# Will this change to a Trainium2 kernel pass its check?

The kernel runs 3 model parts in a row (retnet, hunyuan, clip) on the 8 cores of one Trainium2 chip. It is written with Tile and Bass and kept as a source tree under src/, which a build step joins into one file. The check builds it, runs it in the instruction-level simulator with the race detector on, and compares the outputs with a reference. The source before the change passes.

## The change

~~~diff
--- a/src/common/memory.py
+++ b/src/common/memory.py
@@ -6,14 +6,13 @@
         AREAS[name if "." in name else f"{layer}.{name}"] = at, size
         at += size
 place("retnet", 512, keep=20960)
-place("retnet", 21504, w_o=16384, w_up=16384, landing=49152, small=2112, sends=5728, xts=24672, proj=56320, gap=8192, attn=12288)
+place("retnet", 21504, w_o=16384, w_up=16384, landing=49152, small=2112, sends=5728, xts=24672, proj=56320, cycle=8192, attn=12288)
 place("retnet", "retnet.landing", own_rows=1344, ga8=704, xown=22528, xr=16384, cs=3072, gap=3072, zero=1024, squares=1024)
-place("retnet", "retnet.landing", orecv=24576, opart=12288, osum=4096, cycle=8192)
 place("retnet", "retnet.landing", part=24576, rows=24576)
 place("retnet", "retnet.xts", xT=12288, xall=12384)
 place("retnet", "retnet.xts", w_down=12288)
 place("retnet", "retnet.proj", **{"hunyuan.w_mod01": 11264}, x1=4096)
-place("retnet", 159360, recv=24576, tail=24704)
+place("retnet", 160512, recv=24576, tail=24704)
 place("retnet", "retnet.sends", y=3072)
 place("hunyuan", "retnet.keep", w_o_a=16896, own=4096)
 place("hunyuan", "retnet.w_o", heads=8288, w_ck=2976, memx=4096, m2=512, hT=16896)
@@ -51,10 +50,10 @@
 place("clip", "clip.tokens_bc", w_o=7680)
 STAGES = {
     "retnet start": """
-        fixed r.keep r.w_o r.w_up r.own_rows r.ga8 r.xown r.xr r.cs r.gap r.zero r.squares r.xT r.xall r.proj r.attn""",
-    "retnet attention": "fixed r.keep r.w_o r.w_up r.orecv r.opart r.osum r.small r.sends r.w_down r.xall r.proj r.cycle r.attn",
+        fixed r.keep r.w_o r.w_up r.own_rows r.ga8 r.xown r.xr r.cs r.gap r.zero r.squares r.xT r.xall r.proj r.cycle r.attn""",
+    "retnet attention": "fixed r.keep r.w_o r.w_up r.landing r.small r.sends r.w_down r.xall r.proj r.cycle r.attn",
     "retnet ffn": """
-        fixed r.keep r.w_o r.w_up r.orecv r.opart r.osum r.small r.sends r.w_down r.x1 r.recv r.tail
+        fixed r.keep r.w_o r.w_up r.landing r.small r.sends r.w_down r.x1 r.recv r.tail
         h.w_mod01 h.w_qkv h.w_cv h.early h.m01 h.vectors""",
     "retnet rows": """
         fixed r.keep r.part r.rows r.small r.y r.w_down r.x1 r.recv r.tail
@@ -90,11 +89,11 @@
 BANKS = {
     "retnet": {
         "v_ps": "076000", "g_ps": "543226", "qk_ps": "212613", "st_ps": "27175724", "mix_ps": "045341", "mixT_ps": "534660",
-        "o_ps": "272714145757616171717602", "x1_ps": "353232", "u_ps": "454545", "hidT_ps": "111113", "d_ps": "02670270" + 3 * "0267" + "6734",
+        "o_ps": "175767", "x1_ps": "532323", "u_ps": "454545", "hidT_ps": "111113", "d_ps": "0270" + 4 * "0267" + "6734",
         "sum_ps": "7",
     },
     "hunyuan": {
-        "cond": "4", "mod": "602", "heads": "7", "tp": "012", "qk": "34", "vv": "56", "tq": "7", "first_max": "013501351701",
+        "cond": "4", "mod": "604", "heads": "7", "tp": "012", "qk": "34", "vv": "56", "tq": "7", "first_max": "013501351701",
         "s": "017010101017017017", "st": "24", "pv": "6", "memT": "62", "kT": "6", "vectors": "0",
         "own": "12", "mixT": "3", "acc": "012", "cq": "01", "css": "2", "cs": "34730147", "ctp": "5", "cpv": "6", "m2T": "2",
         "co": "017", "mean": "3", "gate": "56", "var": "4", "bup": "7", "up": "012345", "x2": "67", "dn": "012345",
--- a/src/hunyuan/layer.py
+++ b/src/hunyuan/layer.py
@@ -31,7 +31,7 @@
     "gain": text_gain, "share": text_share,
     "o": lambda L, i: o_group(L, 4 * i),
     "cq": cq_group, "bco": add_b_co, "cn": cq_norm, "cs": cross_scores, "cT": cross_turn, "cv": cross_values,
-    "load": load_cross, "mT": turn_mix2, "co": co_part,
+    "load": load_cross, "sg": split_gate, "mT": turn_mix2, "co": co_part,
 }
 def early_exchanges(L):
     L.m2 = L.tile("m2", [128, 8, KT])
@@ -89,8 +89,6 @@
     centre(L)
     for i, (k0, k1) in enumerate(((0, 3), (3, KT))):
         L.block.broadcast(L.cAll[0][:, :, k0:k1, :], L.cT[:, 0, k0:k1, :], f"c{i}", repeat="R p m t -> S p R m t")
-    finish_mod(L, 3, 3)
-    split_gate(L)
     for g in (0, 4, 8):
         gate_rows(L, g)
     deviation(L)
--- a/src/hunyuan/loads.py
+++ b/src/hunyuan/loads.py
@@ -66,12 +66,12 @@
 def load_attention(L):
     L.wo = square(L, "w_o", *3 * (L.areas["w_o_a"],), *3 * (L.areas["w_o_b"],), inner=KT)
     L.wcq = square(L, "w_cq", *6 * (L.areas["w_cq"],))
+    L.wm345, mod = plan_wmod(L, "mod345_", 33 * 128, 33 * 128, L.areas["w_mod345"], pieces=3)
     o, cq = L.wo.loads("w_o"), L.wcq.loads("w_cq")
-    L.stream.later(o[:3] + cq[:3] + o[3:] + cq[3:])
+    L.stream.later(o[:3] + cq[:3] + o[3:] + mod + cq[3:])
 def load_cross(L):
-    L.wm345, mod = plan_wmod(L, "mod345_", 33 * 128, 33 * 128, L.areas["w_mod345"], pieces=3)
     L.wco = square(L, "w_co", *3 * (L.areas["w_co_a"],), *3 * (L.areas["w_co_b"],))
-    L.stream.later(mod + L.wco.loads("w_co"), seen=L.Vall)
+    L.stream.later(L.wco.loads("w_co"), seen=L.Vall)
 def load_ffn(L):
     L.wup = Tiled(L.ins["w_up"], standing("w_up", *4 * (L.areas["w_up"],)), per=3)
     L.wdn = Tiled(L.ins["w_down"], standing("w_down", *3 * (L.areas["w_down"],)), per=2)
--- a/src/hunyuan/plan.py
+++ b/src/hunyuan/plan.py
@@ -1,14 +1,14 @@
 ORDER_HEADS = """
-D Y3 t01 s2 a2 q0 Y4 s3 z0 n0 a3 q1 Y5 stores t23 z1 n1 h q2 k0 s4 part2 mod2 z2 n2 a4 q3 t4 k1 s5 z3 a5 q4 k2 n3 open z4 t5 n4
+D s2 t01 a2 q0 Y4 s3 z0 n0 a3 q1 Y5 stores t23 z1 n1 h q2 k0 s4 part2 mod2 z2 n2 a4 q3 t4 k1 s5 z3 a5 q4 k2 n3 open z4 t5 n4
 q5 z5 k3 v5 n5 b5 own e000 e001 k4 m5 e002 e100 memT0 memT1 k5 memC0 e101 e010 e011 e012 memC1
 """
 ORDER_ATTENTION = """
 R0 e102 e110 E00 e111 e112 E01 M200 kv00 R1 E02 M201 M202 E10 M210 M211 kv01 V00 E11 M212 E12 V01 V02 R2 M300 M301 E20 M302
 V10 M310 E21 M311 V11 M312 kv10 E22 V12 X0 R3 kz0 V20 E30 kv11 vec V21 E31 kz1 V22 E32 kn0 kn1 V30 V31 V32 X1
 """
-ORDER_OUTPUT = "km0 km1 gain share f21 base w72 mix0 load mix1 o0 o1 o2"
+ORDER_OUTPUT = "km0 km1 gain share f21 base w73 mod w73 mix0 load w72 mix1 o0 o1 o2"
 ORDER_CROSS = """
-cq0 bco cq1 cn0 cq2 cn1 cs0 cq3 cn2 cs1 cT0 cs2 mod cv0 cn3 cT1 cs3 w32 cv1 cT2 w22 mT0 cv2 cT3
-co0 cv3 mT1 co1 mT2 w41 co2
+cq0 bco cq1 cn0 cq2 cn1 cs0 cq3 cn2 cs1 cT0 cs2 w22 cv0 cn3 cT1 cs3 w32 cv1 cT2 w22 mT0 cv2 cT3
+co0 cv3 mT1 f33 co1 sg mT2 w41 co2
 """
 
--- a/src/retnet/attn.py
+++ b/src/retnet/attn.py
@@ -1,5 +1,5 @@
 from src.common.matmul import product, turn
-from src.common.names import ACT, ALU, BF, P
+from src.common.names import ACT, ALU, BF, P, rows, slots
 from src.common.norm import row_moments, rsqrt_pow
 from src.retnet.config import DV, NB, NE
 def scores(L, b):
@@ -43,4 +43,6 @@
     return out
 def turn_mix(L, b):
     L.mixT[b] = turn_rows(L, L.mixg[b], "mixT")
+def share_mix(L, b):
+    L.mix_block.broadcast(slots(L.mr[b][:]), rows(L.mixT[b][:]), f"mix{b}")
 
--- a/src/retnet/config.py
+++ b/src/retnet/config.py
@@ -15,7 +15,7 @@
         "w_k": (None, EVERY),
         "w_v": (None, EVERY),
         "w_g": (None, EVERY),
-        "w_o": (EVERY, None),
+        "w_o": (None, EVERY),
         "w_up": (None, EVERY),
         "w_down": (EVERY, None),
         "g_m": (EVERY,),
@@ -25,20 +25,19 @@
 LATER = NB - len(FIRST)
 LATER_W = LATER * (NJ * P + 2)
 EARLY = (0, 1)
-SENT, X1_SENT = "sent", "x1_sent"
-OPARTS = 3
+SENT = "sent"
 AREA_OF = {
     "own_rows": "own_rows", "ga8": "ga8", "xown": "xown", "xr": "xr", "cos_rows": "cs", "sin_rows": "cs", "gap": "gap",
-    "zero": "zero", "squares": "squares", "orecv": "orecv", "rows": "rows", "xT": "xT", "xall": "xall", "cosT": "proj",
+    "zero": "zero", "squares": "squares", "mr": "landing", "rows": "rows", "xT": "xT", "xall": "xall", "cosT": "proj",
     "sinT": "proj", "qk": "attn", "V": "attn", "recv": "recv", "x1r_late": "tail", "x1_late": "x1", "ys": "y", "": "keep",
 }
 ROTATING = {
     **{f"rope{i}": ("proj", 1) for i in range(4)}, "pT": ("cycle", 2), "mixg": ("cycle", 2), "sg": ("cycle", 3),
     **{name: ("small", 2) for name in ("bn", "mv", "ve", "negm", "rstd", "shift", "x1b", "ss2", "mse2", "rs2")},
-    "x1junk": ("small", 1), "mixT": ("sends", 2), "x1s": ("sends", NB), "hid": ("tail", 2), "hidT": ("tail", 2),
-    "opart": ("opart", OPARTS), "osum": ("osum", 1), "part": ("part", NB), "total": ("tail", 1),
+    "x1junk": ("small", 1), "mixT": ("sends", 4), "x1s": ("sends", 3), "hid": ("tail", 2), "hidT": ("tail", 2),
+    "part": ("part", NB), "total": ("tail", 1),
 }
-TILES = "qk_ps v_ps g_ps qk V sg st_ps pT mix_ps ln mixg mixT opart orecv x1 x1b x1s x1r rs2 u_ps hid hidT part recv rows"
+TILES = "qk_ps v_ps g_ps qk V sg st_ps pT mix_ps ln mixg mixT mr o_ps x1 x1b x1s x1r rs2 u_ps hid hidT part recv rows"
 class Layer(Stages):
     def __init__(self, program, ins, out):
         super().__init__(program, "retnet", ins, out, AREA_OF, ROTATING, ("w_o", "w_up", "w_down"))
--- a/src/retnet/ffn.py
+++ b/src/retnet/ffn.py
@@ -1,9 +1,8 @@
 from src.common.handover import rows_to_all, store
-from src.common.matmul import product
+from src.common.matmul import add_up, product
 from src.common.names import ACT, ALU, BF, CORES, P
 from src.retnet.attn import turn_rows
-from src.retnet.config import D, DV, EARLY, KD, NB, NJ, SENT, X1_SENT
-from src.retnet.sums import partial_sums, sum_on_dve, sum_on_pe, to_owners
+from src.retnet.config import CW, D, DV, KD, NB, NE, NJ, SENT
 def up_proj(L, b):
     L.u_ps[b] = L.bank("u_ps", [P, DV])
     x1 = lambda c, j: L.x1r[b][:, c, j * P:(j + 1) * P].bitcast(BF)
@@ -16,14 +15,28 @@
     L.hidT[b] = turn_rows(L, L.hid[b], "hidT")
 def down_proj(L, b):
     L.part[b] = L.scratch("part", [P, D], BF)
-    partial_sums(L, "d_ps", L.part[b], L.hidT[b], L.wdn)
-    to_owners(L.ffn_block, L.recv[b], L.part[b], f"part{b}", SENT)
+    for g in range(D // DV):
+        cols = slice(g * DV, (g + 1) * DV)
+        ps = L.bank("d_ps", [P, DV])
+        product(L.nc, ps[:], [(L.hidT[b][:, j, :], L.wdn.row(j)[:, cols]) for j in range(NE)], beside=L.beside)
+        L.nc.scalar.copy(L.part[b][:, cols], ps[:])
+    to_owners = dict(rearrange="R p (S n) -> S p R n", sizes={"n": CW})
+    L.ffn_block.broadcast(L.recv[b][:], L.part[b][:], f"part{b}", read=SENT, **to_owners)
 def parts_sent(L):
     L.ffn_block.wait_reads(SENT, NB, L.part.values())
-    L.ffn_block.wait_reads(X1_SENT, NB - len(EARLY), [L.x1s[b] for b in range(len(EARLY), NB)])
 def add_parts(L, b):
-    total = sum_on_dve(L, "total", L.recv[b]) if b < NB - 3 else sum_on_pe(L, "sum_ps", L.recv[b])
-    L.nc.vector.tensor_tensor(out=L.ys[:, b, :], in0=total, in1=L.x1[b][:], op=ALU.add)
+    nc, r = L.nc, L.recv[b]
+    if b < NB - 2:
+        t = L.scratch("total", [P, CORES // 2, CW])
+        nc.vector.tensor_tensor(out=t[:], in0=r[:, 0:4, :], in1=r[:, 4:8, :], op=ALU.add)
+        nc.vector.tensor_tensor(out=t[:, 0:2, :], in0=t[:, 0:2, :], in1=t[:, 2:4, :], op=ALU.add)
+        nc.vector.tensor_tensor(out=t[:, 0, :], in0=t[:, 0, :], in1=t[:, 1, :], op=ALU.add)
+        total = t[:, 0, :]
+    else:
+        ps = L.bank("sum_ps", [P, CW])
+        add_up(nc, ps[:], L.ident, [r[:, i, :] for i in range(CORES)])
+        total = ps[:]
+    nc.vector.tensor_tensor(out=L.ys[:, b, :], in0=total, in1=L.x1[b][:], op=ALU.add)
 def hand_rows(L, b):
     rows_to_all(L.rows_block, L.rows[b], L.ys[:, b, :], f"row{b}", read=SENT)
 def rows_sent(L):
--- a/src/retnet/layer.py
+++ b/src/retnet/layer.py
@@ -2,11 +2,11 @@
 from src.common.names import BF, CORES, P, U16
 from src.common.order import chain, run_words
 from src.common.weights import Tiled, standing
-from src.retnet.attn import fade_scores, norm_gate, norm_stats, scores, turn_mix, values
-from src.retnet.config import CW, EARLY, Layer, NB, NE, NJ, OPARTS, SENT, X1_SENT
+from src.retnet.attn import fade_scores, norm_gate, norm_stats, scores, share_mix, turn_mix, values
+from src.retnet.config import CW, EARLY, H, Layer, NB, NE, NJ, SENT
 from src.retnet.ffn import add_parts, down_proj, gelu, hand_rows, turn_hid, up_proj
 from src.retnet.loads import load_weights, start_tiles
-from src.retnet.out import oparts_sent, out_proj, residual, second_rms, send_x1
+from src.retnet.out import out_proj, residual, second_rms, send_x1
 from src.retnet.plan import ORDER_ATTN, ORDER_LAST_MIX
 from src.retnet.proj import evac_g, evac_v, g_proj, qk_quarter, rope, v_proj
 from src.retnet.startup import startup
@@ -15,12 +15,13 @@
     "f": later_factors, "W": load_weights,
     **{f"q{q}": qk_quarter(n) for n, q in enumerate("abcd")}, "qk": chain(*map(qk_quarter, range(4))), "v": v_proj,
     "g": g_proj, "rope": rope, "V": evac_v, "G": evac_g, "s": scores, "fade": fade_scores, "pv": values,
-    "ln": norm_stats, "gate": norm_gate, "M": turn_mix, "P": out_proj, "r": residual, "X": send_x1,
+    "ln": norm_stats, "gate": norm_gate, "M": chain(turn_mix, share_mix), "T": turn_mix, "m": share_mix,
+    "o": out_proj, "r": residual, "O": chain(out_proj, residual), "X": send_x1,
     "N": second_rms, "U": chain(up_proj, gelu), "t": turn_hid, "D": down_proj, "Y": chain(add_parts, hand_rows),
 }
 def start(program, ins, out):
     L = Layer(program, ins, out)
-    L.wo = Tiled(ins["w_o"], standing("wo", *NE * (L.areas["w_o"],)), per=1, inner=NE)
+    L.wo = Tiled(ins["w_o"], standing("wo", L.areas["w_o"]), inner=NE)
     L.wup = Tiled(ins["w_up"], standing("wup", L.areas["w_up"]), inner=NJ)
     setup_gap(L)
     start_tiles(L)
@@ -38,9 +39,9 @@
     return [L.x1r[b] for b in blocks]
 def attention(L):
     for b in range(NB):
-        L.orecv[b] = L.tile("orecv", [P, CORES, CW], BF)
-    landing = [*L.orecv.values(), *x1_landing(L, "x1r", EARLY)]
-    L.mix_block = L.exchange.open(landing, numbered(mix=NB, mixr=NB, x1_=len(EARLY)) + [X1_SENT], stream="mix")
+        L.mr[b] = L.tile("mr", [P, H, NE, P], BF)
+    landing = [*L.mr.values(), *x1_landing(L, "x1r", EARLY)]
+    L.mix_block = L.exchange.open(landing, numbered(mix=NB, x1_=len(EARLY)), stream="mix")
     run_words(L, ORDER_ATTN, STEPS)
 def last_mix(L):
     run_words(L, ORDER_LAST_MIX, STEPS)
@@ -49,12 +50,10 @@
     for b in range(NB):
         L.recv[b] = L.tile("recv", [P, CORES, CW], BF)
     landing = [*x1_landing(L, "x1r_late", later), *L.recv.values(), *landing]
-    slots = [f"x1_{b}" for b in later] + numbered(part=NB) + [SENT, X1_SENT] + slots
+    slots = [f"x1_{b}" for b in later] + numbered(part=NB) + [SENT] + slots
     L.ffn_block = L.exchange.open(landing, slots, stream="ffn")
+    share_mix(L, NB - 1)
 def open_rows(L, landing, slots):
-    for b in range(NB - OPARTS, NB):
-        oparts_sent(L, b)
-    L.mix_block.wait_reads(X1_SENT, len(EARLY), [L.x1s[b] for b in EARLY])
     L.ys = L.tile("ys", [P, NB, CW], BF)
     for b in range(NB):
         L.rows[b] = L.tile("rows", [P, CORES, CW], BF)
--- a/src/retnet/out.py
+++ b/src/retnet/out.py
@@ -1,26 +1,19 @@
-from src.common.matmul import turn
-from src.common.names import ALU, AX, BF, F32, P, U16
+from src.common.matmul import product, turn
+from src.common.names import ACT, ALU, AX, BF, F32, P, U16
 from src.common.norm import mean_square, rsqrt_pow
-from src.retnet.config import CW, D, EARLY, EPS_RMS, NJ, OPARTS, X1_SENT
-from src.retnet.sums import partial_sums, sum_on_dve, to_owners
+from src.retnet.config import CW, D, EARLY, EPS_RMS, H, NE, NJ
 def out_proj(L, b):
-    if b >= OPARTS:
-        oparts_sent(L, b - OPARTS)
-    L.opart[b] = L.scratch("opart", [P, D], BF)
-    partial_sums(L, "o_ps", L.opart[b], L.mixT[b], L.wo)
-    to_owners(L.mix_block, L.orecv[b], L.opart[b], f"mix{b}", f"mixr{b}")
-def oparts_sent(L, b):
-    L.mix_block.wait_reads(f"mixr{b}", 1, [L.opart[b]])
+    L.o_ps[b] = L.bank("o_ps", [P, CW])
+    product(L.nc, L.o_ps[b][:], [(L.mr[b][:, h, j, :], L.wo.row(h * NE + j)) for h in range(H) for j in range(NE)])
 def residual(L, b):
     nc = L.nc
-    total = sum_on_dve(L, "osum", L.orecv[b])
     L.x1b[b] = L.scratch("x1b", [P, CW], BF)
-    nc.vector.tensor_tensor(out=L.x1b[b][:], in0=total, in1=L.xs[:, b, :], op=ALU.add)
+    nc.vector.tensor_tensor(out=L.x1b[b][:], in0=L.o_ps[b][:], in1=L.xs[:, b, :], op=ALU.add)
     L.x1[b] = L.tile("x1" if b in EARLY else "x1_late", [P, CW])
-    nc.vector.tensor_tensor(out=L.x1[b][:], in0=total, in1=L.xs[:, b, :], op=ALU.add)
+    nc.vector.tensor_tensor(out=L.x1[b][:], in0=L.o_ps[b][:], in1=L.xs[:, b, :], op=ALU.add)
     L.x1s[b] = L.scratch("x1s", [P, NJ * P + 2], U16)
-    junk, total = L.scratch("x1junk", [P, CW], BF), L.x1s[b][:, NJ * P:].bitcast(F32)
-    nc.vector.tensor_tensor_reduce(junk[:], L.x1[b][:], L.x1[b][:], 1.0, 0.0, ALU.mult, ALU.add, accum_out=total)
+    junk = L.scratch("x1junk", [P, CW], BF)
+    nc.scalar.activation(junk[:], L.x1[b][:], ACT.Square, accum_out=L.x1s[b][:, NJ * P:].bitcast(F32))
 def send_x1(L, b):
     nc = L.nc
     ps = L.bank("x1_ps", [P, NJ, P], BF)
@@ -30,7 +23,7 @@
         in1=L.gmT.unsqueeze(2).to_broadcast([P, NJ, P]), op=ALU.mult,
     )
     block = L.mix_block if b in EARLY else L.ffn_block
-    block.broadcast(L.x1r[b][:], L.x1s[b][:], f"x1_{b}", read=X1_SENT)
+    block.broadcast(L.x1r[b][:], L.x1s[b][:], f"x1_{b}")
 def second_rms(L, b):
     nc = L.nc
     ss, mse, L.rs2[b] = (L.scratch(n, [P, 1]) for n in ("ss2", "mse2", "rs2"))
--- a/src/retnet/plan.py
+++ b/src/retnet/plan.py
@@ -7,13 +7,12 @@
 """
 ORDER_ATTN = """
 W0 V0 G0 V1 G1 V2 G2 rope0 qa1 qb1 s0 fade0 qc1 pv0 ln0 qd1 rope1 gate0
-qa2 qb2 qc2 M0 s1 fade1 qd2 pv1 ln1 rope2 gate1 qk3 M1 s2 fade2 f0 rope3
-P0 pv2 ln2 gate2 v3 V3 s3 fade3 P1 M2 g3 G3 pv3 ln3 gate3
-qa4 qb4 qc4 M3 qd4 rope4 P2 r0 v4 V4 s4 fade4 X0 g4 G4 pv4 ln4 r1
-P3 gate4 qk5 M4 rope5 X1 v5 V5 s5 fade5 r2 P4 g5 G5 r3
+qa2 qb2 qc2 M0 s1 fade1 qd2 pv1 ln1 rope2 gate1 qk3 T1 s2 fade2 f0 rope3
+v3 V3 pv2 ln2 gate2 m1 s3 fade3 g3 G3 M2 pv3 ln3 gate3
+qa4 qb4 qc4 M3 qd4 rope4 v4 V4 s4 fade4 g4 G4 pv4 ln4
+qk5 gate4 M4 rope5 O0 v5 V5 X0 O1 s5 fade5 g5 G5 X1
 """
-ORDER_LAST_MIX = "pv5 ln5 N0 gate5 U0 M5"
-FFN_FIRST, FFN_SECOND, FFN_THIRD = "X2 X3 P5", "N1 U1 r4 X4 t0 D0", "t1 r5"
-FFN_FOURTH, FFN_FIFTH = "X5 N2 U2", "N3 Y0 U3 t2 D2 N4 Y1 t3 U4"
-FFN_SIXTH, FFN_LAST = "D3 t4 N5", "Y2 U5 D4 t5"
+ORDER_LAST_MIX = "pv5 ln5 o2 gate5 r2 T5"
+FFN_FIRST, FFN_SECOND, FFN_THIRD = "O3 X2 N0 U0 X3", ("O4 t0 N1 U1", "X4 O5"), "t1 N2 U2 D1 t2 N3 Y0 U3 D2 t3 N4 Y1"
+FFN_LAST = ("U4", "D3 t4 N5 Y2"), ("U5", "D4 t5 Y3")
 
--- a/src/retnet/sums.py
+++ /dev/null
@@ -1,22 +0,0 @@
-from src.common.matmul import add_up, product
-from src.common.names import ALU, CORES, P
-from src.retnet.config import CW, D, DV, NE
-def partial_sums(L, bank, part, lhsT, w):
-    for g in range(D // DV):
-        cols = slice(g * DV, (g + 1) * DV)
-        ps = L.bank(bank, [P, DV])
-        product(L.nc, ps[:], [(lhsT[:, j, :], w.row(j)[:, cols]) for j in range(NE)], beside=L.beside)
-        L.nc.scalar.copy(part[:, cols], ps[:])
-def to_owners(block, recv, part, slot, read):
-    block.broadcast(recv[:], part[:], slot, read=read, rearrange="R p (S n) -> S p R n", sizes={"n": CW})
-def sum_on_dve(L, scratch, r):
-    nc, t = L.nc, L.scratch(scratch, [P, CORES // 2, CW])
-    nc.vector.tensor_tensor(out=t[:], in0=r[:, 0:4, :], in1=r[:, 4:8, :], op=ALU.add)
-    nc.vector.tensor_tensor(out=t[:, 0:2, :], in0=t[:, 0:2, :], in1=t[:, 2:4, :], op=ALU.add)
-    nc.vector.tensor_tensor(out=t[:, 0, :], in0=t[:, 0, :], in1=t[:, 1, :], op=ALU.add)
-    return t[:, 0, :]
-def sum_on_pe(L, bank, r):
-    ps = L.bank(bank, [P, CW])
-    add_up(L.nc, ps[:], L.ident, [r[:, i, :] for i in range(CORES)])
-    return ps[:]
-
--- a/src/schedule.py
+++ b/src/schedule.py
@@ -13,7 +13,7 @@
 from src.hunyuan.mod import finish_mod01, matmuls_mod01, mod01_tiles, mod2_sent, natural_log, share_mod01, silu_cond
 from src.hunyuan.qkv import alloc_heads, ln_apply, ln_stats
 from src.retnet.ffn import parts_sent, rows_sent, store_rows
-from src.retnet.plan import FFN_FIFTH, FFN_FIRST, FFN_FOURTH, FFN_LAST, FFN_SECOND, FFN_SIXTH, FFN_THIRD
+from src.retnet.plan import FFN_FIRST, FFN_LAST, FFN_SECOND, FFN_THIRD
 def run(program, ins, outs):
     with program.tc.manual_schedule():
         program.consts.make()
@@ -33,28 +33,29 @@
     mod01_tiles(h)
     retnet.open_ffn(r, [h.m01], ["m01"])
     retnet.feed_forward(r, FFN_FIRST)
-    silu_cond(h)
-    retnet.feed_forward(r, FFN_SECOND)
     hunyuan_loads.prefetch_qkv(h, [r.x1r[b] for b in (2, 3, 3)])
-    retnet.feed_forward(r, FFN_THIRD)
+    for i, order in enumerate(FFN_SECOND):
+        retnet.feed_forward(r, order)
+        if i == 0:
+            silu_cond(h)
     retnet.open_rows(r, *hunyuan.early_exchanges(h))
     h.rows_block = r.rows_block
+    alloc_heads(h)
     r.beside = matmuls_mod01(h)
-    retnet.feed_forward(r, "D1")
+    retnet.feed_forward(r, "X5 D0")
     share_mod01(h, r.ffn_block, r.beside)
+    hunyuan_loads.prefetch_text(h, r.x1r[5])
     r.beside = ()
-    retnet.feed_forward(r, FFN_FOURTH)
-    hunyuan_loads.prefetch_text(h, r.x1r[5])
-    alloc_heads(h)
-    retnet.feed_forward(r, FFN_FIFTH)
+    retnet.feed_forward(r, FFN_THIRD)
     hunyuan.prepare(h)
     h.x = [rows(r.rows[b][:]) for b in sorted(r.rows)]
     finish_mod01(h)
     h.neghalf = r.neghalf
-    for tt, order in enumerate((FFN_SIXTH, FFN_LAST)):
+    for tt, (up, down) in enumerate(FFN_LAST):
+        retnet.feed_forward(r, up)
         ln_stats(h, tt)
         ln_apply(h, tt)
-        retnet.feed_forward(r, order)
+        retnet.feed_forward(r, down)
     natural_log(h)
     for b in (0, 1, 2):
         store_rows(r, b)
~~~

## Review

The change moves RetNet's output projection from partial sums to a broadcast of mixT, shifts memory areas, drops several read waits and reorders plans. What does src/common/memory.py place around these areas, and which stages list them together?

~~~text
$ cat -n src/common/memory.py | sed -n '1,80p'
1	END = 212832
2	AREAS = {"fixed": (0, 512)}
3	def place(layer, on, **sizes):
4	    at = AREAS[on][0] if isinstance(on, str) else on
5	    for name, size in sizes.items():
6	        AREAS[name if "." in name else f"{layer}.{name}"] = at, size
7	        at += size
8	place("retnet", 512, keep=20960)
9	place("retnet", 21504, w_o=16384, w_up=16384, landing=49152, small=2112, sends=5728, xts=24672, proj=56320, gap=8192, attn=12288)
10	place("retnet", "retnet.landing", own_rows=1344, ga8=704, xown=22528, xr=16384, cs=3072, gap=3072, zero=1024, squares=1024)
11	place("retnet", "retnet.landing", orecv=24576, opart=12288, osum=4096, cycle=8192)
12	place("retnet", "retnet.landing", part=24576, rows=24576)
13	place("retnet", "retnet.xts", xT=12288, xall=12384)
14	place("retnet", "retnet.xts", w_down=12288)
15	place("retnet", "retnet.proj", **{"hunyuan.w_mod01": 11264}, x1=4096)
16	place("retnet", 159360, recv=24576, tail=24704)
17	place("retnet", "retnet.sends", y=3072)
18	place("hunyuan", "retnet.keep", w_o_a=16896, own=4096)
19	place("hunyuan", "retnet.w_o", heads=8288, w_ck=2976, memx=4096, m2=512, hT=16896)
20	place("hunyuan", "retnet.w_o", gathered=16896, part=5632)
21	place("hunyuan", "hunyuan.part", w_o_b=14080, spare=1792)
22	place("hunyuan", "hunyuan.w_mod01", xn=11264)
23	place("hunyuan", "retnet.rows", x=24576)
24	place("hunyuan", "retnet.xall", w_qkv=11616)
25	place("hunyuan", "retnet.small", work=24640, middle=16896, text=13824, kept_a=32800, kept_b=18464, vectors=2784)
26	place("hunyuan", "hunyuan.work", lead=8288, pt=13824, mix=2112)
27	place("hunyuan", "retnet.w_down", w_mod2=8288)
28	place("hunyuan", "hunyuan.work", cross=24640)
29	place("hunyuan", "hunyuan.work", t4=2816, gap_t4=4352, xb=10688, u3=4608)
30	place("hunyuan", "hunyuan.text", gap_xn=2240, memT=4096, w_cv=3392, early=1920, m01=1024)
31	place("hunyuan", "hunyuan.text", second1=5184, second2=5888, gap_tok=640, x2tok=2112)
32	place("hunyuan", "retnet.landing", w_cq=30976, w_co_a=16896)
33	place("hunyuan", "hunyuan.middle", w_co_b=14080)
34	place("hunyuan", "hunyuan.w_o_a", w_up=16896)
35	place("hunyuan", "hunyuan.middle", w_mod345=16896)
36	place("hunyuan", "hunyuan.w_cq", w_down=16896, gate=5632, hid=9216, recv=16896)
37	place("hunyuan", "hunyuan.gate", part_b=5632)
38	place("hunyuan", 8192, part_c=5632, gsl2=704)
39	place("clip", "hunyuan.own", tokens_a=2816, **{"hunyuan.o_a": 1280})
40	place("clip", "hunyuan.recv", xn=5120)
41	place("clip", "hunyuan.w_up", late=15744, **{"hunyuan.o_b": 1152})
42	place("clip", "hunyuan.gathered", h0=6400, hid=6400, x=3200)
43	place("clip", "hunyuan.part", hm=6400, mix=2048, own=5120, temp=512)
44	place("clip", "hunyuan.spare", cols=1792)
45	place("clip", "hunyuan.w_down", w_up=25600, w_down=25600, gap_t4=768, smask=10240, probs=11008, other=7680)
46	place("clip", 135168, w_o_first=7680, pt=4096, recv=9600)
47	place("clip", "clip.recv", xn_a=2560)
48	place("clip", "clip.w_o_first", y=7680)
49	place("clip", "clip.tokens_a", ln=2816)
50	place("clip", "hunyuan.kept_a", w_qkv=20480, masks=2560, rows=960, tokens_bc=7680, yall=15360, ha=6400)
51	place("clip", "clip.tokens_bc", w_o=7680)
52	STAGES = {
53	    "retnet start": """
54	        fixed r.keep r.w_o r.w_up r.own_rows r.ga8 r.xown r.xr r.cs r.gap r.zero r.squares r.xT r.xall r.proj r.attn""",
55	    "retnet attention": "fixed r.keep r.w_o r.w_up r.orecv r.opart r.osum r.small r.sends r.w_down r.xall r.proj r.cycle r.attn",
56	    "retnet ffn": """
57	        fixed r.keep r.w_o r.w_up r.orecv r.opart r.osum r.small r.sends r.w_down r.x1 r.recv r.tail
58	        h.w_mod01 h.w_qkv h.w_cv h.early h.m01 h.vectors""",
59	    "retnet rows": """
60	        fixed r.keep r.part r.rows r.small r.y r.w_down r.x1 r.recv r.tail
61	        h.m01 h.xn h.w_qkv h.heads h.w_ck h.memx h.m2 h.w_cv h.hT h.early h.vectors""",
62	    "hunyuan heads": """
63	        fixed h.hT h.own h.heads h.w_ck h.memx h.m2 h.m01 h.xn h.x h.w_qkv h.memT h.early h.w_mod2 h.w_cv h.kept_a h.kept_b h.vectors""",
64	    "hunyuan attention": """
65	        fixed h.w_o_a h.own h.heads h.w_ck h.memx h.m2 h.m01 h.w_o_b h.pt h.mix h.w_co_b h.memT h.w_cv h.kept_a h.kept_b h.vectors""",
66	    "hunyuan cross": "fixed h.w_o_a h.w_o_b h.w_cq h.w_co_a h.w_co_b h.cross h.second1 h.second2 h.x2tok h.kept_a h.kept_b h.vectors h.gathered",
67	    "hunyuan up": """
68	        fixed h.w_up h.gathered h.part h.w_down h.gate h.hid h.recv h.t4 h.xb h.u3 h.second2 h.x2tok h.kept_b h.vectors
69	        h.o_a c.xn_a
70	        c.tokens_a c.w_qkv c.masks c.rows c.tokens_bc c.cols c.other c.w_o_first""",
71	    "hunyuan down": """
72	        fixed h.part_c h.gsl2 h.o_a h.o_b h.part h.w_down h.part_b h.hid h.recv h.t4 h.x2tok h.kept_b h.vectors
73	        c.h0 c.hid c.x c.mix c.own c.temp c.smask c.probs c.pt c.xn_a
74	        c.tokens_a c.w_qkv c.masks c.rows c.tokens_bc c.cols c.other c.w_o_first""",
75	    "clip start": """
76	        fixed h.o_a h.o_b c.xn c.tokens_a c.h0 c.hid c.x c.hm c.mix c.own c.cols c.other c.w_o_first c.w_qkv c.masks c.rows
77	        c.tokens_bc c.yall c.ha""",
78	    "clip": """
79	        fixed h.o_a h.o_b c.late c.ln c.h0 c.hid c.x c.hm c.mix c.own c.cols c.w_up c.w_down c.other c.smask c.pt c.probs
80	        c.y c.recv c.temp c.w_qkv c.masks c.rows c.w_o c.yall c.ha""",
~~~

The page shows the places before the change; the diff fills the landing area with mr tiles and moves recv plus tail up by 1152 bytes. Open hazards: sends overwritten while read (mixT four slots, x1s three), w_mod345 placed early. Where are broadcast, wait_reads and open defined?

~~~text
$ grep -rnE 'def (broadcast|wait_reads|open|scratch|tile|bank|stage|later|standing|loads|reuse)\b|^class |wait_reads|\.exchange\b' src
src/retnet/config.py:42:class Layer(Stages):
src/retnet/startup.py:9:class Start:
src/retnet/layer.py:1:from src.common.exchange import numbered
src/retnet/layer.py:29:    block = L.exchange.open_first([L.xall], "xT")
src/retnet/layer.py:43:    L.mix_block = L.exchange.open(landing, numbered(mix=NB, mixr=NB, x1_=len(EARLY)) + [X1_SENT], stream="mix")
src/retnet/layer.py:53:    L.ffn_block = L.exchange.open(landing, slots, stream="ffn")
src/retnet/layer.py:57:    L.mix_block.wait_reads(X1_SENT, len(EARLY), [L.x1s[b] for b in EARLY])
src/retnet/layer.py:61:    L.rows_block = L.exchange.open([*L.rows.values(), *landing], numbered(row=NB) + [SENT] + slots, stream="rows")
src/retnet/ffn.py:22:    L.ffn_block.wait_reads(SENT, NB, L.part.values())
src/retnet/ffn.py:23:    L.ffn_block.wait_reads(X1_SENT, NB - len(EARLY), [L.x1s[b] for b in range(len(EARLY), NB)])
src/retnet/ffn.py:30:    L.rows_block.wait_reads(SENT, NB, [L.ys])
src/retnet/out.py:13:    L.mix_block.wait_reads(f"mixr{b}", 1, [L.opart[b]])
src/hunyuan/config.py:43:class Layer(Stages):
src/hunyuan/layer.py:1:from src.common.exchange import numbered
src/hunyuan/layer.py:46:    L.block = L.first = L.exchange.open(landing, ["m345", "own", "k", "v", "mix0", "mix1"], reads=1, stream="ffn")
src/hunyuan/layer.py:81:    L.block = L.exchange.open([*L.cAll, L.rall, L.x2tok], numbered(c=3) + ["rall", "x2"])
src/hunyuan/layer.py:110:    L.block = L.exchange.open([*L.recv, *landing], numbered(part=NT, sent=HALVES) + slots, reads=NT, stream="last")
src/hunyuan/mod.py:62:    L.rows_block.wait_reads("m2_read", 1, [L.part2])
src/hunyuan/ffn.py:109:    L.block.wait_reads(f"sent{half}", n, [L.part[tt] for tt in range(half * n, half * n + n)])
src/schedule.py:31:        program.exchange.close()
src/common/handover.py:30:class LeftOver:
src/common/arena.py:9:class Arena:
src/common/arena.py:18:    def bank(self, name, shape, dtype, b):
src/common/arena.py:21:class Banks:
src/common/arena.py:28:class GivenBanks(Banks):
src/common/arena.py:34:class Ring:
src/common/arena.py:43:class Area:
src/common/arena.py:53:    def tile(self, name, shape, dtype, at=None):
src/common/stream.py:5:class Load:
src/common/stream.py:12:class Gate:
src/common/stream.py:14:class Stream:
src/common/stream.py:62:    def later(self, plan, seen=None, behind=None):
src/common/weights.py:4:def standing(name, *places):
src/common/weights.py:9:class Tiled:
src/common/weights.py:29:    def loads(self, key):
src/common/exchange.py:6:class Exchange:
src/common/exchange.py:12:    def open(self, landing, slots, reads=0, settle=True, **how):
src/common/exchange.py:31:class Block:
src/common/exchange.py:37:    def broadcast(self, dst, src, slot, read=None, **pattern):
src/common/exchange.py:43:    def wait_reads(self, slot, count, sources):
(62 lines in all)
~~~

The grep placed open, broadcast and wait_reads in src/common/exchange.py at lines 12, 37 and 43. What does a broadcast without a read name do about its source tile being overwritten, and what does open require of its landing tiles and slots?

~~~text
$ cat -n src/common/exchange.py | sed -n '1,70p'
1	from contextlib import ExitStack
2	from src.common.arms import ARMS, Me, popcount
3	from src.common.names import CHIP, CORES, ENG
4	def numbered(**counts):
5	    return [f"{name}{i}" for name, n in counts.items() for i in range(n)]
6	class Exchange:
7	    RING = 44
8	    def __init__(self, tc):
9	        self.tc, self.block, self.unsettled = tc, None, []
10	    def open_first(self, landing, slot):
11	        return self.open(landing, numbered(unused=self.RING - 1) + [slot])
12	    def open(self, landing, slots, reads=0, settle=True, **how):
13	        self.close(settle)
14	        stack = ExitStack()
15	        assert len(slots) + reads <= self.RING, "the ring is too small"
16	        landing = [t[:] for t in landing]
17	        cc = stack.enter_context(self.tc.collective(replica_groups=CHIP, shared_outs=landing, sems=len(slots) + reads, **how))
18	        self.block = Block(self.tc, cc, stack, slots)
19	        return self.block
20	    def close(self, settle=True):
21	        if self.block is not None:
22	            self.unsettled.append(self.block)
23	            if settle:
24	                self.settle()
25	            self.block.stack.close()
26	            self.block = None
27	    def settle(self):
28	        for block in self.unsettled:
29	            block.settle(0)
30	        self.unsettled = []
31	class Block:
32	    def __init__(self, tc, cc, stack, slots):
33	        self.tc, self.cc, self.stack = tc, cc, stack
34	        self.slot = dict(zip(slots, cc.sems))
35	        self.reads = list(cc.sems[len(slots):])
36	        self.reading = []
37	    def broadcast(self, dst, src, slot, read=None, **pattern):
38	        cc, pattern = self.cc, pattern or {"repeat": "R p f -> S p R f"}
39	        local = None if read is None else self.slot[read]
40	        inc = cc.remote_dma_broadcast_einops(dst, src, remote_sem=self.slot[slot], local_sem=local, **pattern)
41	        cc.wait_inc(self.slot[slot], inc, acquire=[dst])
42	        return cc.last_trigger
43	    def wait_reads(self, slot, count, sources):
44	        inc = count * self.tc.nc.gpsimd.remote_dma_broadcast_local_sem_inc
45	        self.cc.wait_inc(self.slot[slot], inc, acquire_for_writing=[t[:] for t in sources], block_collective=True)
46	    def send(self, slot, build, mask, sources, landing, increments, receivers=range(CORES)):
47	        self.settle(len(self.reads) - 1)
48	        arrived, read = self.slot[slot], self.reads[0]
49	        self.reads.append(self.reads.pop(0))
50	        for arm in self.tc.SwitchCoreId([ENG.Pool], n=ARMS):
51	            me = Me(arm, arrived)
52	            self.cc.remote_dma_fused(build(me), local_sem=read)
53	            if len(receivers) < CORES and me.core in receivers:
54	                self.cc.wait_inc(arrived, increments, acquire=landing)
55	        self.reading.append((slot, read, popcount(mask), sources))
56	        if len(receivers) == CORES:
57	            self.cc.wait_inc(arrived, increments, acquire=landing)
58	    def settle(self, left):
59	        while len(self.reading) > left:
60	            _, read, count, sources = self.reading.pop(0)
61	            self.cc.wait_inc(read, count, acquire_for_writing=sources, block_collective=True)
62	    def release(self, slot):
63	        while any(pending[0] == slot for pending in self.reading):
64	            self.settle(len(self.reading) - 1)
~~~

broadcast passes local_sem None when no read name is given. What does the library do for a source tile when local_sem is None, and where does it require a read wait?

~~~text
$ grep -rnE 'local_sem|acquire_for_writing|def wait_inc|last_trigger' lib/concourse
(library or docs, not printed)
~~~

Hazard under test beside the sends is the order of steps in the FFN and rows stages. How does src/retnet/layer.py drive startup, attention, FFN, open_rows and the x1 landings?

~~~text
$ cat -n src/retnet/layer.py | sed -n '1,75p'
1	from src.common.exchange import numbered
2	from src.common.names import BF, CORES, P, U16
3	from src.common.order import chain, run_words
4	from src.common.weights import Tiled, standing
5	from src.retnet.attn import fade_scores, norm_gate, norm_stats, scores, turn_mix, values
6	from src.retnet.config import CW, EARLY, Layer, NB, NE, NJ, OPARTS, SENT, X1_SENT
7	from src.retnet.ffn import add_parts, down_proj, gelu, hand_rows, turn_hid, up_proj
8	from src.retnet.loads import load_weights, start_tiles
9	from src.retnet.out import oparts_sent, out_proj, residual, second_rms, send_x1
10	from src.retnet.plan import ORDER_ATTN, ORDER_LAST_MIX
11	from src.retnet.proj import evac_g, evac_v, g_proj, qk_quarter, rope, v_proj
12	from src.retnet.startup import startup
13	from src.retnet.tables import later_factors, row_stats, setup_fade, setup_gap
14	STEPS = {
15	    "f": later_factors, "W": load_weights,
16	    **{f"q{q}": qk_quarter(n) for n, q in enumerate("abcd")}, "qk": chain(*map(qk_quarter, range(4))), "v": v_proj,
17	    "g": g_proj, "rope": rope, "V": evac_v, "G": evac_g, "s": scores, "fade": fade_scores, "pv": values,
18	    "ln": norm_stats, "gate": norm_gate, "M": turn_mix, "P": out_proj, "r": residual, "X": send_x1,
19	    "N": second_rms, "U": chain(up_proj, gelu), "t": turn_hid, "D": down_proj, "Y": chain(add_parts, hand_rows),
20	}
21	def start(program, ins, out):
22	    L = Layer(program, ins, out)
23	    L.wo = Tiled(ins["w_o"], standing("wo", *NE * (L.areas["w_o"],)), per=1, inner=NE)
24	    L.wup = Tiled(ins["w_up"], standing("wup", L.areas["w_up"]), inner=NJ)
25	    setup_gap(L)
26	    start_tiles(L)
27	    startup(L)
28	    L.stream.hold(L.nc.gpsimd, "v7")
29	    block = L.exchange.open_first([L.xall], "xT")
30	    L.stream.hold(L.nc.gpsimd, "q1")
31	    L.sent_xt = block.broadcast(L.xall[:], L.xown[:], "xT")
32	    row_stats(L)
33	    setup_fade(L)
34	    return L
35	def x1_landing(L, name, blocks):
36	    for b in blocks:
37	        L.x1r[b] = L.tile(name, [P, CORES, NJ * P + 2], U16)
38	    return [L.x1r[b] for b in blocks]
39	def attention(L):
40	    for b in range(NB):
41	        L.orecv[b] = L.tile("orecv", [P, CORES, CW], BF)
42	    landing = [*L.orecv.values(), *x1_landing(L, "x1r", EARLY)]
43	    L.mix_block = L.exchange.open(landing, numbered(mix=NB, mixr=NB, x1_=len(EARLY)) + [X1_SENT], stream="mix")
44	    run_words(L, ORDER_ATTN, STEPS)
45	def last_mix(L):
46	    run_words(L, ORDER_LAST_MIX, STEPS)
47	def open_ffn(L, landing, slots):
48	    later = range(len(EARLY), NB)
49	    for b in range(NB):
50	        L.recv[b] = L.tile("recv", [P, CORES, CW], BF)
51	    landing = [*x1_landing(L, "x1r_late", later), *L.recv.values(), *landing]
52	    slots = [f"x1_{b}" for b in later] + numbered(part=NB) + [SENT, X1_SENT] + slots
53	    L.ffn_block = L.exchange.open(landing, slots, stream="ffn")
54	def open_rows(L, landing, slots):
55	    for b in range(NB - OPARTS, NB):
56	        oparts_sent(L, b)
57	    L.mix_block.wait_reads(X1_SENT, len(EARLY), [L.x1s[b] for b in EARLY])
58	    L.ys = L.tile("ys", [P, NB, CW], BF)
59	    for b in range(NB):
60	        L.rows[b] = L.tile("rows", [P, CORES, CW], BF)
61	    L.rows_block = L.exchange.open([*L.rows.values(), *landing], numbered(row=NB) + [SENT] + slots, stream="rows")
62	def feed_forward(L, order):
63	    run_words(L, order, STEPS)
~~~

The library grep pointed to lib/concourse/open_sends.py. The old sends of the output projection's parts and of x1 named a read semaphore; the new sends of mixT and x1 do not. What do the header lines say guards each kind?

~~~text
$ cat -n lib/concourse/open_sends.py | sed -n '1,60p'
(library or docs, not printed)
~~~

The tile areas and rings of RetNet come from src/retnet/config.py. What are NB, NE, NJ, H and CW, and which area does each tile and scratch take?

~~~text
$ cat -n src/retnet/config.py | sed -n '1,75p'
1	from src.common.arena import Banks
2	from src.common.names import CORES, EVERY, P
3	from src.common.program import Stages
4	T, D, H, DV = 768, 2048, 8, 512
5	NB = T // P
6	KD = D // P
7	CW = D // CORES
8	NJ = CW // P
9	NE = DV // P
10	EPS_RMS = 1e-6
11	EPS_LN = 1e-5
12	def input_shard_spec() -> dict[str, tuple]:
13	    return {
14	        "w_q": (None, EVERY),
15	        "w_k": (None, EVERY),
16	        "w_v": (None, EVERY),
17	        "w_g": (None, EVERY),
18	        "w_o": (EVERY, None),
19	        "w_up": (None, EVERY),
20	        "w_down": (EVERY, None),
21	        "g_m": (EVERY,),
22	        "log_decay": (EVERY,),
23	    }
24	FIRST = (0, 1, 2)
25	LATER = NB - len(FIRST)
26	LATER_W = LATER * (NJ * P + 2)
27	EARLY = (0, 1)
28	SENT, X1_SENT = "sent", "x1_sent"
29	OPARTS = 3
30	AREA_OF = {
31	    "own_rows": "own_rows", "ga8": "ga8", "xown": "xown", "xr": "xr", "cos_rows": "cs", "sin_rows": "cs", "gap": "gap",
32	    "zero": "zero", "squares": "squares", "orecv": "orecv", "rows": "rows", "xT": "xT", "xall": "xall", "cosT": "proj",
33	    "sinT": "proj", "qk": "attn", "V": "attn", "recv": "recv", "x1r_late": "tail", "x1_late": "x1", "ys": "y", "": "keep",
34	}
35	ROTATING = {
36	    **{f"rope{i}": ("proj", 1) for i in range(4)}, "pT": ("cycle", 2), "mixg": ("cycle", 2), "sg": ("cycle", 3),
37	    **{name: ("small", 2) for name in ("bn", "mv", "ve", "negm", "rstd", "shift", "x1b", "ss2", "mse2", "rs2")},
38	    "x1junk": ("small", 1), "mixT": ("sends", 2), "x1s": ("sends", NB), "hid": ("tail", 2), "hidT": ("tail", 2),
39	    "opart": ("opart", OPARTS), "osum": ("osum", 1), "part": ("part", NB), "total": ("tail", 1),
40	}
41	TILES = "qk_ps v_ps g_ps qk V sg st_ps pT mix_ps ln mixg mixT opart orecv x1 x1b x1s x1r rs2 u_ps hid hidT part recv rows"
42	class Layer(Stages):
43	    def __init__(self, program, ins, out):
44	        super().__init__(program, "retnet", ins, out, AREA_OF, ROTATING, ("w_o", "w_up", "w_down"))
45	        self.bank = Banks(self.arena, "retnet")
46	        self.beside = ()
47	        for name in TILES.split():
48	            setattr(self, name, {})
~~~

The mod345 weights move from load_cross to load_attention, so their bytes and stream position may clash. finish_mod and split_gate move to words f33 and sg in the cross order. In src/hunyuan/layer.py, which steps stand behind those words and where is the m345 block opened?

~~~text
$ cat -n src/hunyuan/layer.py | sed -n '1,80p'
1	from src.common.exchange import numbered
2	from src.common.handover import own_rows
3	from src.common.names import ACT, BF
4	from src.common.order import known_at_end, run_words
5	from src.common.planner import Cost, act, mm
6	from src.hunyuan.attn import alloc_attention, alloc_mix, exp_scores, first_max, max_row, score_max, share_mix, weigh_values
7	from src.hunyuan.config import D, E, H, HALF, HT, KT, M_TXT, NT, OWN, RUN, SL
8	from src.hunyuan.cross import (
9	    add_b_co, alloc_cross, co_part, cq_group, cq_norm, cross_scores, cross_turn, cross_values, text_gain, text_kv,
10	    text_bias, text_copy, text_norm, text_scale, text_share, text_turn, turn_mix2,
11	)
12	from src.hunyuan.ffn import (
13	    COLUMNS, HALVES, alloc_ffn, centre, deviation, down_columns, down_finish, down_matmul, gate_rows, hand_rows, own_gate,
14	    move_gate, parts_sent, prepare_up, residual_rows, send_part, split_gate, up_first, up_second,
15	)
16	from src.hunyuan.loads import load_attention, load_cross, load_down, load_ffn
17	from src.hunyuan.mod import finish_mod, part_mod2, share_mod2, share_mod345
18	from src.hunyuan.oproj import o_group, residual_base, turn_mix
19	from src.hunyuan.plan import ORDER_ATTENTION, ORDER_CROSS, ORDER_HEADS, ORDER_OUTPUT
20	from src.hunyuan.qkv import (
21	    alloc_qkv_phase, ln_apply, ln_stats, qk_bias, qk_norm, qk_rms, qk_turn, qkv_matmul, turn_tiles, v_bias, v_matmul,
22	)
23	from src.hunyuan.vectors import setup_constants, turn_head_vectors, turn_vectors
24	STEPS = {
25	    "t": turn_tiles, "s": ln_stats, "a": ln_apply, "q": qkv_matmul, "v": v_matmul, "z": qk_bias, "b": v_bias, "n": qk_rms,
26	    "m": qk_norm, "k": qk_turn, "h": turn_head_vectors,
27	    "own": lambda L: own_tokens(L), "part": lambda L, _: part_mod2(L), "mod": lambda L, i=345: share_mod2(L) if i == 2 else share_mod345(L), "e": first_max,
28	    "E": exp_scores, "V": weigh_values, "M": score_max, "R": max_row, "X": share_mix,
29	    "w": lambda L, bank, n: L.warm_pe(bank, n), "memT": text_turn, "memC": text_copy,
30	    "kv": text_kv, "kz": text_bias, "kn": text_norm, "km": text_scale, "vec": turn_vectors, "f": finish_mod, "base": residual_base, "mix": turn_mix,
31	    "gain": text_gain, "share": text_share,
32	    "o": lambda L, i: o_group(L, 4 * i),
33	    "cq": cq_group, "bco": add_b_co, "cn": cq_norm, "cs": cross_scores, "cT": cross_turn, "cv": cross_values,
34	    "load": load_cross, "mT": turn_mix2, "co": co_part,
35	}
36	def early_exchanges(L):
37	    L.m2 = L.tile("m2", [128, 8, KT])
38	    return [L.m2], ["m2", "m2_read"]
39	def open_first(L):
40	    L.m345 = L.tile("m345", [128, 8, 3 * KT])
41	    L.Kall = L.tile("Kall", [128, 8, 2, M_TXT], BF)
42	    L.Vall = L.tile("Vall", [128, 8, 2, 2, E + 1], BF)
43	    L.mixg = [L.tile(f"mixg{hf}", [HALF, 8, SL], BF) for hf in range(2)]
44	    L.own = L.tile("own", [OWN, D], BF)
45	    landing = [L.m345, L.Kall, L.Vall, *L.mixg, L.own]
46	    L.block = L.first = L.exchange.open(landing, ["m345", "own", "k", "v", "mix0", "mix1"], reads=1, stream="ffn")
47	def own_tokens(L):
48	    own_rows(L.block, L.own[:], L.x, "own", RUN)
49	    L.block.release("own")
50	def prepare(L):
51	    alloc_qkv_phase(L)
52	    setup_constants(L)
53	def heads(L, more):
54	    alloc_attention(L)
55	    run_words(L, ORDER_HEADS, STEPS | more)
56	def attention(L):
57	    nc = L.nc
58	    L.kc = L.tile("kc", [128, 2, M_TXT], BF)
59	    L.vc = L.tile("vc", [128, 2, 2, E + 1], BF)
60	    nc.gpsimd.memset(L.vc[:, :, :, E:E + 1], 1.0)
61	    nc.gpsimd.memset(L.kc[64:128, :, :], 0.0)
62	    L.xpT = L.tile("xpT", [128, KT, OWN])
63	    L.x1T = L.tile("x1T", [128, KT, OWN])
64	    L.x1b = L.tile("x1b", [128, KT, OWN], BF)
65	    L.mixT = L.tile("mixT", [128, KT, OWN], BF)
66	    alloc_mix(L)
67	    load_attention(L)
68	    with nc.named_scope("self_attention"):
69	        run_words(L, ORDER_ATTENTION, STEPS)
70	def output(L):
71	    L.nc.scalar.preload_act_table_set("natural_log_exp_and_others")
72	    run_words(L, ORDER_OUTPUT, STEPS)
73	def open_second(L):
74	    L.rstd = L.tile("rstd", [128, OWN])
75	    L.qc = L.tile("qc", [E, H, OWN], BF)
76	    L.cT = L.tile("cT", [128, 2, KT, HALF], BF)
77	    L.x2rows = L.tile("x2rows", [OWN, D], BF)
78	    L.rall = L.tile("rall", [128, 8, OWN])
79	    L.x2tok = L.tile("x2tok", [128, NT, SL], BF)
80	    L.cAll = [L.tile("cAll", [128, 8, KT, HALF], BF) for _ in range(2)]
~~~

The open point is where part345 and m345 lie, now written earlier. Which area does src/hunyuan/config.py give them?

~~~text
$ cat -n src/hunyuan/config.py | sed -n '1,60p'
1	from src.common.arena import Banks
2	from src.common.matmul import warm
3	from src.common.names import EVERY, F32
4	from src.common.program import Stages
5	T, D, H, E = 768, 1408, 16, 88
6	KT = D // 128
7	NT = T // 128
8	M_TXT, D_TXT = 256, 1024
9	HID = 6144 // 8
10	HT = HID // 128
11	SL = D // 8
12	OWN = T // 8
13	HALF = OWN // 2
14	RUN = 16
15	SCALE = 0.106600358
16	EPS = 1e-6
17	def input_shard_spec():
18	    cols, rows, vec = (None, EVERY), (EVERY, None), (EVERY,)
19	    return {
20	        "cond": cols, "w_mod": rows,
21	        "w_q": cols, "w_k": cols, "w_v": cols, "b_q": vec, "b_k": vec, "b_v": vec,
22	        "w_ck": cols, "w_cv": cols, "b_ck": vec, "b_cv": vec,
23	        "w_up": cols, "b_up": vec, "w_down": rows,
24	    }
25	AREA_OF = {
26	    "cond": "early", "b01": "early", "bqkv": "early", "sil": "early", "part01": "early",
27	    "hrows": "early", "m01": "m01", "mod01": "m01", "m2": "m2", "own": "own", "memx": "memx", "memT": "memT", "w_ck": "w_ck", "w_cv": "w_cv",
28	    "vrows": "vectors", "bckv": "vectors",
29	    "Kall": "kept_a", "Vall": "kept_a", "mixg": "kept_a", "kc": "kept_a", "vc": "kept_a", "x1T": "kept_a",
30	    "x1b": "kept_a", "mixT": "kept_a", "qT": "heads", "kT": "heads", "V": "heads", "hT": "hT",
31	    "qc": "second1", "cT": "second1", "x2rows": "second2", "rall": "second2", "x2tok": "x2tok", "cAll": "gathered",
32	    "mix2": "cross", "x2b": "cross", "csq": "cross", "gate": "gate", "hid": "hid", "xb": "xb", "recv": "recv",
33	    "part_a": "part", "part_b": "part_b", "part_c": "part_c", "gsl2": "gsl2",
34	    "": "kept_b",
35	}
36	ROTATING = {
37	    "xh": ("xn", 4), "pt": ("pt", 3), "mix": ("mix", 2), "u": ("kept_a", 2), "p": ("cross", 2), "cpt": ("cross", 2),
38	    "q2": ("cross", 2), "u3": ("u3", 3), "t4": ("t4", 1),
39	    **{name: ("kept_b", 2) for name in ("sq", "rec", "cneg", "crec")}, "lnst": ("kept_b", 3), "z": ("kept_b", 3),
40	    **{name: ("kept_b", 4) for name in ("ss", "zn", "neg", "negb")},
41	}
42	PLACED = "w_o_a w_o_b w_mod01 w_mod2 w_mod345 w_qkv w_cq w_co_a w_co_b w_up w_down o_a o_b"
43	class Layer(Stages):
44	    def __init__(self, program, ins, out):
45	        super().__init__(program, "hunyuan", ins, out, AREA_OF, ROTATING, PLACED.split())
46	        self.bank = Banks(self.arena, "hunyuan")
47	    def warm_pe(self, bank, n):
48	        warm(self.nc, self.arena.bank("warm", [128, 512], F32, bank)[:], self.wide[:, 0:128], self.wide[:], n)
~~~

Tiles default to kept_b in src/hunyuan/config.py. New hazard: x1r_late[4] is read by U4 after prepare, and kept_b starts at 191584 inside tail. prepare calls alloc_qkv_phase and setup_constants before U4, and ln_stats runs between U4 and D3. Which tiles of which sizes does src/hunyuan/vectors.py place by default in kept_b during prepare, and which are written there?

~~~text
$ cat -n src/hunyuan/vectors.py | sed -n '1,60p'
1	from src.common.names import ALU, BF
2	from src.common.order import scoped
3	from src.common.weights import as_columns
4	from src.hunyuan.config import E, EPS, SCALE
5	def setup_constants(L):
6	    nc = L.nc
7	    L.eps = L.tile("eps", [128, 1])
8	    nc.vector.memset(L.eps[:], EPS)
9	    L.wide = L.tile("wide", [128, 512], BF)
10	    nc.vector.memset(L.wide[:], 1.0)
11	    L.modT = L.tile("modT", [128, 66])
12	@scoped
13	def turn_head_vectors(L):
14	    nc = L.nc
15	    ps = L.bank("heads", [128, 1, 32], BF)
16	    L.headT = L.tile("headT", [E, 20])
17	    as_columns(nc, ps, L.hrows[:], L.ident, L.headT[:])
18	    L.gk = L.tile("gk", [E, 2])
19	    for i in range(2):
20	        q, k = (L.headT[:, j:j + 1] for j in (2 * i, 2 * i + 1))
21	        nc.vector.scalar_tensor_tensor(L.gk[:, i:i + 1], q, SCALE, k, ALU.mult, ALU.mult)
22	@scoped
23	def turn_vectors(L):
24	    nc = L.nc
25	    ps = L.bank("vectors", [128, 1, 96], BF)
26	    L.vecT = L.tile("vecT", [128, 83])
27	    as_columns(nc, ps, L.vrows[:], L.ident, L.vecT[:])
28	    nc.vector.tensor_scalar(L.vecT[:, 22:33], L.vecT[:, 22:33], 1.0, None, ALU.add)
~~~

The same overlap depends on ln_stats. Which tiles and rings does src/hunyuan/qkv.py allocate there, with what sizes, and in what order?

~~~text
$ cat -n src/hunyuan/qkv.py | sed -n '1,75p'
1	from src.common.matmul import accumulate, product, turn
2	from src.common.names import ACT, ALU, BF, each
3	from src.common.norm import row_moments, rsqrt_ln, rsqrt_pow
4	from src.common.order import scoped
5	from src.hunyuan.config import D, E, EPS, KT, NT, SL, T
6	LAST = NT - 1
7	@scoped
8	def ln_stats(L, tt):
9	    nc = L.nc
10	    st = L.st[tt] = L.scratch("lnst", [128, 27])
11	    row_moments(nc, L.x[tt][:, 0:D], st[:], st[:, 24:26], chunks=4)
12	    nc.vector.tensor_scalar(st[:, 25:26], st[:, 25:26], EPS, None, ALU.add)
13	    rsqrt_pow(nc, st[:, 26:27], st[:, 25:26], L.neghalf[:])
14	@scoped
15	def ln_apply(L, tt):
16	    st = L.st[tt]
17	    L.xn[tt] = L.scratch("xh", [128, D], BF)
18	    L.nc.vector.tensor_scalar(L.xn[tt][:], L.x[tt][:, 0:D], st[:, 24:25], st[:, 26:27], ALU.subtract, ALU.mult)
19	@scoped
20	def turn_tiles(L, *tts):
21	    nc = L.nc
22	    xhs, t0, n = [L.xn[tt] for tt in tts], tts[0], len(tts)
23	    for g, act in ((0, False), (4, True), (8, LAST not in tts)):
24	        k = min(4, KT - g)
25	        tp = L.bank("tp", [128, 1024], BF)
26	        tpv = tp[:, 0:4 * 128 * n].rearrange("p (k c) -> p k c", c=128 * n)
27	        for kk in range(k):
28	            turn(nc, tpv[:, kk, :].rearrange("p (i c) -> p i c", i=n), [xh[:, g + kk::KT] for xh in xhs], L.ident)
29	        for kk in range(k):
30	            kt = g + kk
31	            dst = L.hT[:, kt, 128 * t0:128 * (t0 + n)]
32	            sc, sh = L.mod01[:, KT + kt:KT + kt + 1], L.mod01[:, kt:kt + 1]
33	            if act:
34	                nc.scalar.activation(dst, tpv[:, kk, :], ACT.Identity, bias=sh, scale=sc)
35	            else:
36	                nc.vector.tensor_scalar(dst, tpv[:, kk, :], sc, sh, ALU.mult, ALU.add)
37	def lhs(L, tt, kt):
38	    return L.hT[:, kt, 128 * tt:128 * tt + 128]
39	@scoped
40	def qkv_matmul(L, tt):
41	    qk = L.acc[tt] = L.bank("qk", [128, 2, SL])
42	    vv = None if tt == LAST else L.bank("vv", [128, SL])
43	    L.vv[tt] = vv
44	    for kt in range(KT):
45	        for i in range(2):
46	            accumulate(L.nc, [(qk[:, i, :], lhs(L, tt, kt), L.wqkv[i].row(kt), i == 0 and kt == 0, kt == KT - 1)])
47	        if vv is not None:
48	            product(L.nc, vv[:], [(lhs(L, tt, kt), L.wqkv[2].row(kt))], opens=kt == 0, closes=kt == KT - 1)
49	@scoped
50	def v_matmul(L, tt):
51	    L.vv[tt] = L.bank("vv", [128, SL])
52	    product(L.nc, L.vv[tt][:], [(lhs(L, tt, kt), L.wqkv[2].row(kt)) for kt in range(KT)])
53	@scoped
54	def qk_bias(L, tt):
55	    z = L.z[tt] = L.scratch("z", [128, 4, E])
56	    bias = L.bqkv[:].rearrange("p (a e) -> p a e", e=E)
57	    L.nc.vector.tensor_tensor(z[:], L.acc[tt][:].rearrange("p a (h e) -> p (a h) e", e=E), bias[:, 0:4, :], ALU.add)
58	    if tt != LAST:
59	        v_bias(L, tt)
60	def v_bias(L, tt):
61	    bias = L.bqkv[:].rearrange("p (a e) -> p a e", e=E)
62	    L.nc.vector.tensor_tensor(L.V[:, tt, :, 0:E], L.vv[tt][:].rearrange("p (a e) -> p a e", e=E), bias[:, 4:6, :], ALU.add)
63	@scoped
64	def qk_rms(L, tt):
65	    L.rms[tt] = rms_of(L, L.z[tt][:])
66	    if tt != LAST:
67	        qk_norm(L, tt, L.nc.gpsimd)
68	def qk_norm(L, tt, engine=None):
69	    L.qn[tt] = L.scratch("zn", [128, 4, E], BF)[:]
70	    (engine or L.nc.vector).tensor_tensor(L.qn[tt], L.z[tt][:], each(L.rms[tt], E), ALU.mult)
71	@scoped
72	def qk_turn(L, tt):
73	    nc, qn = L.nc, L.qn[tt]
74	    tq = L.bank("tq", [128, 4, 128], BF)
75	    turn(nc, tq, [qn[:, i, :] for i in range(4)], L.ident)
~~~

src/hunyuan/qkv.py lines 1 to 75 did not show the allocation functions; setup_constants takes 32 plus 1024 plus 288 bytes, giving 1344 bytes of kept_b. What do alloc_qkv_phase and alloc_heads allocate ahead of those, and what is written before U4?

~~~text
$ cat -n src/hunyuan/qkv.py | sed -n '76,135p'
76	    cols = slice(128 * tt, 128 * tt + 128)
77	    q, k = L.qT[0:E, :, cols], L.kT[0:E, :, cols]
78	    if tt == LAST - 2:
79	        nc.vector.tensor_copy(q, tq[0:E, 0:2, :])
80	        nc.vector.tensor_scalar(k, tq[0:E, 2:4, :], L.gk[:, 0:1], None, ALU.mult)
81	    else:
82	        nc.scalar.copy(q, tq[0:E, 0:2, :])
83	        nc.scalar.activation(k, tq[0:E, 2:4, :], ACT.Copy, scale=L.gk[:, 0:1])
84	def rms_of(L, z):
85	    rows, n = z.shape[0], z.shape[1]
86	    ss = L.scratch("ss", [128, 4])[0:rows, 0:n]
87	    for i in range(n):
88	        sq = L.scratch("sq", [128, E], BF)[0:rows, :]
89	        L.nc.scalar.activation(sq, z[:, i, :], ACT.Square, accum_out=ss[:, i:i + 1])
90	    rsqrt_ln(L.nc, ss, ss, 1.0 / E, L.eps)
91	    return ss
92	def alloc_heads(L):
93	    nc = L.nc
94	    L.qT = L.tile("qT", [128, 2, T], BF)
95	    L.kT = L.tile("kT", [128, 2, T], BF)
96	    L.V = L.tile("V", [128, NT, 2, E + 1], BF)
97	    nc.gpsimd.memset(L.qT[64:128, :, :], 0.0)
98	    nc.gpsimd.memset(L.kT[64:128, :, :], 0.0)
99	    nc.gpsimd.memset(L.kT[96:97, :, :], 1.0)
100	    nc.gpsimd.memset(L.V[:, :, :, E:E + 1], 1.0)
101	def alloc_qkv_phase(L):
102	    L.hT = L.tile("hT", [128, KT, T], BF)
103	    L.st, L.xn, L.acc, L.vv, L.z, L.rms, L.qn, L.kn, L.kz, L.memp = ({} for _ in range(10))
~~~

The last lines show alloc_qkv_phase placing hT as its sole tile. Tiled's row mapping stays unread. Does the changed kernel pass?

## Verdict

1. The change broadcasts mixT into mr tiles instead of partial sums, drops read semaphores, moves recv and tail by 1152 bytes, and loads mod345 earlier.
2. Layout: six mr tiles of 8x4x128x2 = 8192 bytes fill landing's 49152. Sends hold 4x1024 + 3x544 = 5728.
3. The heaviest risk is U4 reading x1r[4] after prepare. Tail starts at 160512 + 24576 = 185088, so x1r[4] starts at 185088 + 2x4128 = 193344. kept_b starts at 191584; eps, wide and modT take 32 + 1024 + 288 and three lnst slots 384, ending at 193312. No overlap.
4. PSUM: D0 (banks 0, 2, 7) avoids mod01's bank 6.
5. Writes to part come after O5, and rows opens after O5, so mr is dead by then.
6. w_mod345 (128064 to 144960) is loaded after the QKV words; "mod" reads it before "load" overwrites it with w_co_b. f33 precedes sg.
7. Open: sources of sends without local_sem (mixT, x1s) likely wait on Tile's own completion semaphores; w_o's row mapping and semaphore reuse were not read. These are weighed as likely sound.

Forecast: passes.

## The check

~~~text
tile_stack_retnet_hunyuan_clip_b.py: 50 modules, 3127 lines
Relative error of output 0 in the simulator: 4.580e-03
Relative error of output 1 in the simulator: 5.366e-03
Relative error of output 2 in the simulator: 6.734e-03
1 passed
~~~

## What the pass rests on

The kernel passed, and the sum put x1r[4] at 193344 against a kept_b end of 193312. A break of that offset depends on what Tile does where an older overlapping tile still has later readers. What does 02-tile.md say from line 62 on?

~~~text
$ cat -n docs/trainium-docs/programming-models/02-tile.md | sed -n '62,112p'
(library or docs, not printed)
~~~

The break also needs an exact line to copy and no other user of the name. Which lines of src set the place of recv and tail, and which call x1_landing, prepare or FFN_LAST now?

~~~text
$ grep -rnE 'recv=24576, tail|x1_landing|hunyuan\.prepare|FFN_LAST|FFN_THIRD|L\.wide|def prepare' src
src/retnet/layer.py:36:def x1_landing(L, name, blocks):
src/retnet/layer.py:43:    landing = [*L.mr.values(), *x1_landing(L, "x1r", EARLY)]
src/retnet/layer.py:52:    landing = [*x1_landing(L, "x1r_late", later), *L.recv.values(), *landing]
src/retnet/plan.py:16:FFN_FIRST, FFN_SECOND, FFN_THIRD = "O3 X2 N0 U0 X3", ("O4 t0 N1 U1", "X4 O5"), "t1 N2 U2 D1 t2 N3 Y0 U3 D2 t3 N4 Y1"
src/retnet/plan.py:17:FFN_LAST = ("U4", "D3 t4 N5 Y2"), ("U5", "D4 t5 Y3")
src/hunyuan/layer.py:50:def prepare(L):
src/hunyuan/vectors.py:9:    L.wide = L.tile("wide", [128, 512], BF)
src/hunyuan/vectors.py:10:    nc.vector.memset(L.wide[:], 1.0)
src/hunyuan/ffn.py:29:def prepare_up(L):
src/schedule.py:16:from src.retnet.plan import FFN_FIRST, FFN_LAST, FFN_SECOND, FFN_THIRD
src/schedule.py:49:    retnet.feed_forward(r, FFN_THIRD)
src/schedule.py:50:    hunyuan.prepare(h)
src/schedule.py:54:    for tt, (up, down) in enumerate(FFN_LAST):
src/common/memory.py:15:place("retnet", 160512, recv=24576, tail=24704)
src/clip/layer.py:73:def prepare(k):
~~~

Lines 62 to 88 did not state outright what a later read of an overlapped tile does; they name compile deadlocks and a simulator report for some cases. Do the lines just above, on offset tiles, decide it for a tile in the same pool?

~~~text
$ cat -n docs/trainium-docs/programming-models/02-tile.md | sed -n '44,64p'
(library or docs, not printed)
~~~

02-tile.md says of tiles placed with offset= that the first write to one waits for the last use of the tiles written before on the same bytes, so the x1r offset would likely cost time, not correctness. The bank of D0 beside mod01 is the next candidate. How does product consume the matmuls given as beside?

~~~text
$ grep -rnE 'beside|^def |next\(|yield|start=|matmul\(' src/common/matmul.py
2:def product(nc, out, pairs, opens=True, closes=True, beside=(), **how):
6:        done = nc.tensor.matmul(out, lhsT, rhs, start=first, stop=last, **how)
7:        next(iter(beside), None)
9:def accumulate(nc, slots):
11:        done = nc.tensor.matmul(out, lhsT, rhs, start=opens, stop=last, skip_group_check=True)
13:def warm(nc, bank, stationary, moving, n):
15:        nc.tensor.matmul(bank, stationary, moving, start=True, stop=True)
16:def turn(nc, out, pieces, ident):
21:def add_up(nc, out, ident, parts, **how):
23:def split(nc, parts, src):
~~~

The bank string of d_ps decides which banks D0 takes while mod01 runs beside it. Which exact lines of src now hold d_ps, the mod string and the places where matmuls_mod01 is set and drained?

~~~text
$ grep -rnE 'd_ps|"mod": |matmuls_mod01|share_mod01|r\.beside|"X5 D0"' src
src/retnet/ffn.py:20:        ps = L.bank("d_ps", [P, DV])
src/hunyuan/layer.py:27:    "own": lambda L: own_tokens(L), "part": lambda L, _: part_mod2(L), "mod": lambda L, i=345: share_mod2(L) if i == 2 else share_mod345(L), "e": first_max,
src/hunyuan/mod.py:47:def matmuls_mod01(L):
src/hunyuan/mod.py:49:def share_mod01(L, block, matmuls):
src/schedule.py:13:from src.hunyuan.mod import finish_mod01, matmuls_mod01, mod01_tiles, mod2_sent, natural_log, share_mod01, silu_cond
src/schedule.py:44:    r.beside = matmuls_mod01(h)
src/schedule.py:45:    retnet.feed_forward(r, "X5 D0")
src/schedule.py:46:    share_mod01(h, r.ffn_block, r.beside)
src/schedule.py:48:    r.beside = ()
src/common/memory.py:92:        "o_ps": "175767", "x1_ps": "532323", "u_ps": "454545", "hidT_ps": "111113", "d_ps": "0270" + 4 * "0267" + "6734",
src/common/memory.py:96:        "cond": "4", "mod": "604", "heads": "7", "tp": "012", "qk": "34", "vv": "56", "tq": "7", "first_max": "013501351701",
~~~

src/common/memory.py line 92 holds the d_ps string, product calls next on beside after each matmul, and schedule.py lines 44 to 46 put mod01's matmuls beside D0. Does giving D0 the banks 0, 2, 6, 7 stop the build?

The string d_ps starts with 0270, so D0 avoids bank 6, which mod01's matmuls fill beside it. D0 makes 4 groups of 4 matmuls, of which the first 12 matmuls are each followed by one mod01 step; mod01 needs 11 steps of two and then a twelfth with its tensor_reduce. Starting with 0267 puts D0's third group into bank 6 at matmul 9. That matmul should wait for the last use of the mod tile, whose later matmuls stand behind it on the tensor engine, so the wait can never end.

~~~diff
--- a/src/common/memory.py
+++ b/src/common/memory.py
@@ -89,7 +89,7 @@
 BANKS = {
     "retnet": {
         "v_ps": "076000", "g_ps": "543226", "qk_ps": "212613", "st_ps": "27175724", "mix_ps": "045341", "mixT_ps": "534660",
-        "o_ps": "175767", "x1_ps": "532323", "u_ps": "454545", "hidT_ps": "111113", "d_ps": "0270" + 4 * "0267" + "6734",
+        "o_ps": "175767", "x1_ps": "532323", "u_ps": "454545", "hidT_ps": "111113", "d_ps": "0267" + 4 * "0267" + "6734",
         "sum_ps": "7",
     },
     "hunyuan": {
~~~

The build stops with a deadlock from Tile's scheduler, naming a tile slot or release in PSUM between a d_ps tile and the mod tile in bank 6, before any core runs.

~~~text
tile_stack_retnet_hunyuan_clip_b.py: 50 modules, 3127 lines
E   concourse.bass_interp.DeadlockException: Deadlock detected!
E   Tile d_ps_273_1855 (needed by I-1856, InstMatmult from src/common/matmul.py:6) is waiting for a slot of tag 'offset=12288 bytes=2048 bufs=1 align_bytes=32' of pool 'banks' (bufs=1); all of that tag's slots are held by mod_271_1828.
E   If the tiles on a line above must be live at the same time, raise bufs= for their tag or give some of them another tag.
E   If tiles on the same bytes must be live at the same time, give one of them other bytes, for example with offset= or a larger ring window.
Core 0 deadlocked waiting for tile slot d_ps_273_1855 (space=PSUM, bytes=262144, tag=Some("offset=12288 bytes=2048 bufs=1 align_bytes=32_banks_98")) in I-1856
(cores stuck: [0]; every core's waits and its program are in check.log)
1 failed
~~~

## Why

In src/schedule.py the changed kernel puts mod01's matmuls beside D0; product in src/common/matmul.py calls next on beside after each matmul, so the two interleave. mod01's PSUM tile lies in bank 6. With D0 in banks 0, 2, 7, 0 the check passed. With 0, 2, 6, 7 D0's third group needed bank 6 ahead of mod01's remaining matmuls, and Tile's scheduler deadlocked at the build: d_ps_273_1855 waited for the slot at offset 12288, 6 times 2048, held by mod_271_1828. The runs do not isolate the sends without read semaphores, the moved recv and tail, or the earlier mod345 load. In these versions, the down projection interleaved with mod01's matmuls (D1 before the change, D0 after it) built with banks 0, 2, 7, 0; interleaved D0 with 0, 2, 6, 7 deadlocked.

Read before the verdict: src/common/memory.py:1-80, src/common/exchange.py:1-70, src/retnet/layer.py:1-75, lib/concourse/open_sends.py:1-60, src/retnet/config.py:1-75, src/hunyuan/layer.py:1-80, src/hunyuan/config.py:1-60, src/hunyuan/vectors.py:1-60, src/hunyuan/qkv.py:1-75, src/hunyuan/qkv.py:76-135.
